# Will this change to a Trainium2 kernel pass its check?

The kernel runs 3 model parts in a row (gemma1b, dsv2, olmo1) on the 8 cores of one Trainium2 chip. It is written with Tile and Bass and kept as a source tree under src/, which a build step joins into one file. The check builds it, runs it in the instruction-level simulator with the race detector on, and compares the outputs with a reference. The source before the change passes.

## The change

~~~diff
--- a/src/common/leave.py
+++ b/src/common/leave.py
@@ -1,10 +1,10 @@
 from src.common.arena import half
-def rows(nc, s, banks, ident, src, tokens, tiles, out, first=()):
+def rows(nc, s, banks, ident, src, tokens, tiles, out, first=(), each=8):
     pe, act, dve = s.pe, s.act, s.dve
     for line, count in first:
         nc.tensor.wait_ge(line.sem, count)
-    for g, at in enumerate(range(0, tiles, 8)):
-        n = min(8, tiles - at)
+    for g, at in enumerate(range(0, tiles, each)):
+        n = min(each, tiles - at)
         for k in range(n):
             last = nc.tensor.transpose(half(banks[g])[:tokens, 128 * k : 128 * k + 128], src(at + k), ident[:, :])
         full = pe.up(last)
--- a/src/dsv2/output.py
+++ b/src/dsv2/output.py
@@ -3,9 +3,9 @@
 from src.dsv2.config import OWN, SPLIT
 HALF = 128 * SPLIT
 def rows(env, m, half, every, place):
-    c, bank, nat = env.c, env.banks[2 + half], (m.nat0, m.nat1)[half]
-    with env.lanes.section("dsv2.rows", [m.y1t, c.ident, nat, bank]) as s:
-        leave.rows(env.nc, s, [bank], c.ident, lambda k: m.y1t[:, SPLIT * half + k, :], OWN, SPLIT, nat)
+    c, banks, nat = env.c, env.banks[2:4], (m.nat0, m.nat1)[half]
+    with env.lanes.section("dsv2.rows", [m.y1t, c.ident, nat, *banks]) as s:
+        leave.rows(env.nc, s, banks, c.ident, lambda k: m.y1t[:, SPLIT * half + k, :], OWN, SPLIT, nat, each=SPLIT // 2)
     env.nc.scalar.dma_start(place(every[half])(0), nat[:OWN, :])
 def buffers(env):
     return [env.nc.dram_tensor(f"y1_all{half}", [8 * OWN, HALF], BF16) for half in range(2)]
--- a/src/olmo1/plan.py
+++ b/src/olmo1/plan.py
@@ -14,6 +14,7 @@
     "rs": (A + 20704, [128, 8], F32),
     "h": (A + 20512, [128, 16, 6], BF16),
     "hall": (A + 13280, [128, 8, 16, 6], BF16),
+    "hp": (A + 17504, [128, 16, 48], BF16),
     "qk": (A + 14816, [128, 192], BF16),
     "turned": (A + 15200, [128, 192], F32),
     "qr": (A + 15968, [128, 192], BF16),
--- a/src/olmo1/token.py
+++ b/src/olmo1/token.py
@@ -2,15 +2,16 @@
 from src.olmo1.config import HEADS, PAIRS, SEQS, TILES
 def run(env, m):
     nc, lanes, c, b = env.nc, env.lanes, env.c, env.banks
-    uses = [m.hall, m.wq, m.wk, m.wv, m.qk, m.turned, m.qr, m.vt, m.prod, c.turn64, c.gain, *b[:3]]
+    uses = [m.hall, m.hp, m.wq, m.wk, m.wv, m.qk, m.turned, m.qr, m.vt, m.prod, c.turn64, c.gain, *b[:3]]
     with lanes.section("olmo.token", uses) as s:
         pe, act, dve = s.pe, s.act, s.dve
+        nc.tensor.wait_ge(dve.sem, dve.up(nc.vector.tensor_copy(m.hp[:].rearrange("p n (c t) -> p c n t", c=8), m.hall[:])))
         for i, w in enumerate((m.wq, m.wk, m.wv)):
             bank = b[0] if i < 2 else b[1]
             for h in range(HEADS):
                 at = PAIRS * (i % 2) + SEQS * h
                 for k in range(TILES):
-                    last = nc.tensor.matmul(bank[:, at : at + SEQS], w[:, k, 128 * h : 128 * h + 128], m.hall[:, :, k, :], start=k == 0, stop=k == TILES - 1)
+                    last = nc.tensor.matmul(bank[:, at : at + SEQS], w[:, k, 128 * h : 128 * h + 128], m.hp[:, k, :], start=k == 0, stop=k == TILES - 1)
             if i:
                 full = pe.up(last)
             if i == 1:
--- a/src/schedule.py
+++ b/src/schedule.py
@@ -113,7 +113,7 @@
         r.gather(3, d.y0a[:, FOLDED:, :])
         d_latent.run(env, d)
         r.gather(4, d.lat[:])
-        stream.sent(env.lanes, [g.pause])
+        stream.sent(env.lanes)
         stream.gate()
         stream.run([load] for load in lifts[1:3])
         nc.scalar.preload_act_table_set(GELU)
@@ -147,7 +147,7 @@
         d_attn_out.run(env, d, True)
         r.gather(4, d.h2b0[:])
         r.gather(5, d.h2b1[:])
-        stream.sent(env.lanes, [g.pause, g.pause, g.pause])
+        stream.sent(env.lanes, [g.pause, g.pause])
         env.nc.scalar.preload_act_table_set(SILU)
         d_ffn.lift(env, d)
 def dsv2_ffn(env, d, g, o):
@@ -155,7 +155,7 @@
     stream.gate()
     stream.run(d_layer.lower_loads(env, d))
     more = o_layer.loads(env, o)
-    stream.run((more["k"][:2], more["k"][2:]))
+    stream.run((more["k"][:1], more["k"][1:2]))
     env.nc.scalar.preload_act_table_set(LOG_EXP)
     g_fold.start(env, g, True)
     d_ffn.pack_more(env, d)
@@ -176,7 +176,7 @@
         env.stream.run((more["qkv"][:1], more["qkv"][1:]))
         g_output.own(env, g, y0)
         r.to_rank0(6, g.nat[:48, :], g_output.place(y0))
-        d_ffn.lift_piece(env, d, 3, 6)
+        d_ffn.lift_piece(env, d, 3, 5)
         nc.scalar.preload_act_table_set(LOG_EXP)
         d_fold.first(env, d)
         o_cache.run(env, o, 0)
@@ -185,15 +185,19 @@
         o_entry.finish(env, o)
         r.gather(1, o.h[:])
         r.scatter(5, d.y1t[:, :, 0:6].rearrange("p (s n) t -> p s n t", s=8))
-        env.stream.sent(env.lanes)
+        env.stream.sent(env.lanes, [g.pause, g.pause])
         env.stream.gate()
-        env.stream.run((more["v"], more["wo"]))
+        env.stream.run((more["k"][2:], more["v"], more["wo"]))
         o_scores.prepare(env, o)
+        nc.scalar.preload_act_table_set(SILU)
+        d_ffn.lift_piece(env, d, 5, 6)
+        nc.scalar.preload_act_table_set(LOG_EXP)
+        d_ffn.lower_piece(env, d, 0, 4)
+        o_token.run(env, o)
+        d_ffn.lower_piece(env, d, 4, 9)
+        r.scatter(3, d.partb0[:])
         o_cache.run(env, o, 2)
         o_cache.run(env, o, 3)
-        d_ffn.lower_piece(env, d, 0, 9)
-        o_token.run(env, o)
-        r.scatter(3, d.partb0[:])
         d_ffn.lower_piece(env, d, 9, 14, o_scores.products(env, o, each=4))
         o_scores.weights(env, o)
         d_ffn.lower_piece(env, d, 14, 16)
~~~

## Review

The change touches src/schedule.py, src/olmo1/token.py, src/olmo1/plan.py, src/dsv2/output.py and src/common/leave.py. What order of sections, gathers and gates does src/schedule.py give in lines 95 to 174?

~~~text
$ cat -n src/schedule.py | sed -n '95,174p'
95	    d_ffn.prepare(env, d.gate0, d.gate1, d.up0)
96	    d_keys.prepare(env, d)
97	    keys = d_layer.fold_kv(env, d, lambda i: range(3 * i - 12, 3 * i - 9) if i >= 4 else ())
98	    queries = d_layer.fold_q(env, d, lambda i: (i - 2,) if 2 <= i < 8 else range(6, 9) if i == 8 else ())
99	    g_ffn.first(env, g, keys, queries)
100	def dsv2_attention(env, d, g, o):
101	    nc, tc, stream = env.nc, env.tc, env.stream
102	    lifts = d_layer.lift_loads(env, d)
103	    with Round(tc, [g.sumsa0[:], g.sumsa1[:], d.yall0[:], d.yall1[:], d.latall[:]]) as r:
104	        r.scatter(0, g.parta0[:])
105	        r.scatter(1, g.parta1[:])
106	        stream.sent(env.lanes)
107	        stream.gate()
108	        stream.batch(lifts[0])
109	        g_ffn.lift_piece(env, g, 0, 4)
110	        nc.scalar.preload_act_table_set(LOG_EXP)
111	        g_fold.run(env, g, False, d.y0a)
112	        r.gather(2, d.y0a[:, :FOLDED, :])
113	        r.gather(3, d.y0a[:, FOLDED:, :])
114	        d_latent.run(env, d)
115	        r.gather(4, d.lat[:])
116	        stream.sent(env.lanes, [g.pause])
117	        stream.gate()
118	        stream.run([load] for load in lifts[1:3])
119	        nc.scalar.preload_act_table_set(GELU)
120	        g_ffn.lift_piece(env, g, 4, 7, banks=(3, 4, 6))
121	        d_ffn.prepare(env, d.up1)
122	        d_ffn.prepare_lower(env, d)
123	        stream.batch(lifts[3])
124	        nc.scalar.preload_act_table_set(LOG_EXP)
125	        d_queries.squares(env, d)
126	        d_queries.products(env, d, 0)
127	        d_queries.products(env, d, 1)
128	        d_queries.turn(env, d)
129	        d_keys.rotary(env, d)
130	        d_keys.run(env, d)
131	    env.nc.gpsimd.tensor_copy(env.c.y0t[:, :, :OWN], d.y0a[:])
132	    d_scores.run(env, d)
133	def dsv2_out(env, d, g, o):
134	    stream = env.stream
135	    with Round(env.tc, [d.sumsx[:], d.sums0[:], d.sums1[:], d.hall2a[:], d.hall2b0[:], d.hall2b1[:], g.sumsb[:]]) as r:
136	        d_mix.start(env, d)
137	        r.scatter(0, d.partx[:])
138	        d_mix.products(env, d, 0)
139	        r.scatter(1, d.part0[:])
140	        d_mix.products(env, d, 1)
141	        r.scatter(2, d.part1[:])
142	        g_ffn.lower_piece(env, g, 0, 4)
143	        d_attn_out.run(env, d, False)
144	        r.gather(3, d.h2a[:])
145	        g_ffn.lower_piece(env, g, 4, 9)
146	        r.scatter(6, g.partb[:])
147	        d_attn_out.run(env, d, True)
148	        r.gather(4, d.h2b0[:])
149	        r.gather(5, d.h2b1[:])
150	        stream.sent(env.lanes, [g.pause, g.pause, g.pause])
151	        env.nc.scalar.preload_act_table_set(SILU)
152	        d_ffn.lift(env, d)
153	def dsv2_ffn(env, d, g, o):
154	    stream = env.stream
155	    stream.gate()
156	    stream.run(d_layer.lower_loads(env, d))
157	    more = o_layer.loads(env, o)
158	    stream.run((more["k"][:2], more["k"][2:]))
159	    env.nc.scalar.preload_act_table_set(LOG_EXP)
160	    g_fold.start(env, g, True)
161	    d_ffn.pack_more(env, d)
162	    g_fold.finish(env, g, True, env.c.y0t)
163	    env.nc.scalar.preload_act_table_set(SILU)
164	    d_ffn.lift_piece(env, d, 0, 3, split=SPLIT)
165	    d_ffn.lower(env, d)
166	    g_output.rows(env, g)
167	def tail(env, g, d, o, outs):
168	    nc, tc = env.nc, env.tc
169	    y0, y1 = g_output.buffer(env), d_output.buffers(env)
170	    into = [d.sumsa[:], o.hall[:], o.mixall[:], d.sumsb0[:], d.sumsb1[:], o.res[:], y0[:], y1[0][:], y1[1][:], o.rows[:]]
171	    with Round(tc, into) as r:
172	        r.scatter(0, d.parta[:])
173	        env.stream.sent(env.lanes)
174	        env.stream.gate()
~~~

Which sections follow in src/schedule.py after line 174, up to the end of the OLMo token part?

~~~text
$ cat -n src/schedule.py | sed -n '175,254p'
175	        more = o_layer.loads(env, o)
176	        env.stream.run((more["qkv"][:1], more["qkv"][1:]))
177	        g_output.own(env, g, y0)
178	        r.to_rank0(6, g.nat[:48, :], g_output.place(y0))
179	        d_ffn.lift_piece(env, d, 3, 6)
180	        nc.scalar.preload_act_table_set(LOG_EXP)
181	        d_fold.first(env, d)
182	        o_cache.run(env, o, 0)
183	        o_entry.start(env, o, d.y1t)
184	        o_cache.run(env, o, 1)
185	        o_entry.finish(env, o)
186	        r.gather(1, o.h[:])
187	        r.scatter(5, d.y1t[:, :, 0:6].rearrange("p (s n) t -> p s n t", s=8))
188	        env.stream.sent(env.lanes)
189	        env.stream.gate()
190	        env.stream.run((more["v"], more["wo"]))
191	        o_scores.prepare(env, o)
192	        o_cache.run(env, o, 2)
193	        o_cache.run(env, o, 3)
194	        d_ffn.lower_piece(env, d, 0, 9)
195	        o_token.run(env, o)
196	        r.scatter(3, d.partb0[:])
197	        d_ffn.lower_piece(env, d, 9, 14, o_scores.products(env, o, each=4))
198	        o_scores.weights(env, o)
199	        d_ffn.lower_piece(env, d, 14, 16)
200	        r.scatter(4, d.partb1[:])
201	        o_scores.flip(env, o)
202	        o_mix.run(env, o)
203	        r.gather(2, o.mix[:])
204	        on_rank0(tc, lambda: g_output.store(env, y0, outs[0], after=r.last_send()))
205	        d_fold.second(env, d, 0)
206	        d_output.rows(env, d, 0, y1, g_output.place)
207	        r.to_rank0(7, d.nat0[:32, :], g_output.place(y1[0]))
208	        on_rank0(tc, lambda: d_output.store(env, y1, 0, outs[1]))
209	        d_fold.second(env, d, 1)
210	        d_output.rows(env, d, 1, y1, g_output.place)
211	        r.to_rank0(8, d.nat1[:32, :], g_output.place(y1[1]))
212	        o_output.project(env, o)
213	        r.to_rank0(9, o.y[:48, :], o_output.place(o.rows))
214	        on_rank0(tc, lambda: (o_output.store_own(env, o, outs[2]), d_output.store(env, y1, 1, outs[1]), o_output.store(env, o, outs[2])))
~~~

Where does src/olmo1/plan.py place its tiles, and which of them lie in the bytes from A + 17504 on?

~~~text
$ cat -n src/olmo1/plan.py | sed -n '1,80p'
1	from src.common.arena import BF16, F32, WEIGHT as W, WORK as A
2	TABLE = {
3	    **{f"k{i}": (W + 71424 + 6144 * i, [128, 24, 128], BF16) for i in range(4)},
4	    "v": (W + 46848, [128, 96, 128], BF16),
5	    "wq": (W + 96000, [128, 16, 256], BF16),
6	    "wk": (W + 104192, [128, 16, 256], BF16),
7	    "wv": (W + 138752, [128, 16, 256], BF16),
8	    "wo0": (W + 112384, [128, 8, 256], BF16),
9	    "wo1": (W + 146944, [128, 8, 256], BF16),
10	    "mean": (A + 3264, [128, 6], F32),
11	    "cen": (A + 2496, [128, 16, 6], F32),
12	    "cg": (A + 2880, [128, 16, 6], F32),
13	    "sq": (A + 20320, [128, 16, 6], BF16),
14	    "rs": (A + 20704, [128, 8], F32),
15	    "h": (A + 20512, [128, 16, 6], BF16),
16	    "hall": (A + 13280, [128, 8, 16, 6], BF16),
17	    "qk": (A + 14816, [128, 192], BF16),
18	    "turned": (A + 15200, [128, 192], F32),
19	    "qr": (A + 15968, [128, 192], BF16),
20	    "vt": (A + 16352, [128, 96], F32),
21	    "prod": (A + 16736, [128, 96], F32),
22	    "s": (A + 17120, [128, 96], F32),
23	    "st": (A + 17504, [128, 16], F32),
24	    "p": (A + 17568, [128, 128], BF16),
25	    "inv": (A + 17824, [128, 96], F32),
26	    "ps": (A + 11520, [128, 128], BF16),
27	    "pt": (A + 11776, [128, 2, 96], BF16),
28	    "new": (A + 18528, [128, 128], F32),
29	    "t": (A + 19040, [128, 96], F32),
30	    "mix": (A + 19424, [128, 2, 48], BF16),
31	    "mixall": (A + 52256, [128, 8, 2, 48], BF16),
32	    "res": (A + 30400, [128, 8, 2, 6], BF16),
33	    "yt": (A + 30592, [128, 96], BF16),
34	    "rows": (A + 7424, [128, 1792], BF16),
35	    "y": (A + 31296, [128, 256], BF16),
36	}
~~~

In src/schedule.py o_scores.prepare stands before o_token, and in src/olmo1/plan.py hp covers A + 17504 to A + 19040 (16 x 48 x 2 = 1536 bytes), the bytes of st, p, inv and new. What does src/olmo1/token.py wait for, and which tiles does it write?

~~~text
$ cat -n src/olmo1/token.py | sed -n '1,60p'
1	from src.common.consts import ALU
2	from src.olmo1.config import HEADS, PAIRS, SEQS, TILES
3	def run(env, m):
4	    nc, lanes, c, b = env.nc, env.lanes, env.c, env.banks
5	    uses = [m.hall, m.wq, m.wk, m.wv, m.qk, m.turned, m.qr, m.vt, m.prod, c.turn64, c.gain, *b[:3]]
6	    with lanes.section("olmo.token", uses) as s:
7	        pe, act, dve = s.pe, s.act, s.dve
8	        for i, w in enumerate((m.wq, m.wk, m.wv)):
9	            bank = b[0] if i < 2 else b[1]
10	            for h in range(HEADS):
11	                at = PAIRS * (i % 2) + SEQS * h
12	                for k in range(TILES):
13	                    last = nc.tensor.matmul(bank[:, at : at + SEQS], w[:, k, 128 * h : 128 * h + 128], m.hall[:, :, k, :], start=k == 0, stop=k == TILES - 1)
14	            if i:
15	                full = pe.up(last)
16	            if i == 1:
17	                nc.scalar.wait_ge(pe.sem, full)
18	                qk = act.up(nc.scalar.copy(m.qk[:], b[0][:, : 2 * PAIRS]))
19	        nc.tensor.wait_ge(act.sem, qk)
20	        swapped = pe.up(nc.tensor.matmul(b[2][:, : 2 * PAIRS], c.turn64[:, :], m.qk[:, :], start=True, stop=True))
21	        nc.scalar.wait_ge(pe.sem, full)
22	        act.up(nc.scalar.copy(m.vt[:], b[1][:, :PAIRS]))
23	        nc.vector.wait_ge(pe.sem, swapped)
24	        t = dve.up(nc.vector.tensor_scalar(m.turned[:], b[2][:, : 2 * PAIRS], c.gain[:, 93:94], None, ALU.mult))
25	        nc.vector.wait_ge(act.sem, qk)
26	        nc.vector.wait_ge(dve.sem, t)
27	        t = dve.up(nc.vector.scalar_tensor_tensor(m.qr[:], b[0][:, : 2 * PAIRS], c.gain[:, 92:93], m.turned[:], ALU.mult, ALU.add))
28	        nc.vector.wait_ge(dve.sem, t)
29	        dve.up(nc.vector.tensor_tensor(m.prod[:], m.qr[:, :PAIRS], m.qr[:, PAIRS:], ALU.mult))
~~~

Which tiles does o_scores.prepare write before o_token runs, and does it touch st, p, inv or new?

~~~text
$ cat -n src/olmo1/scores.py | sed -n '1,80p'
1	from concourse import mybir
2	from src.common.arena import half
3	from src.common.consts import ACT, ALU
4	from src.olmo1.config import CHUNK, HALF, PAIRS, SCALE, SEQS, cached
5	def products(env, m, each=3):
6	    nc, c, b = env.nc, env.c, env.banks
7	    keys = (m.k0, m.k1, m.k2, m.k3)
8	    def steps(s):
9	        for _ in range(12):
10	            yield
11	        nc.tensor.matmul(b[3][:PAIRS, 0:1], m.prod[:, :], c.ones32[:, :], start=True, stop=True)
12	        for pair in range(PAIRS):
13	            chunk, at = divmod(cached(pair), CHUNK)
14	            last = nc.tensor.matmul(b[0][:, pair : pair + 1], keys[chunk][:, at, :], m.qr[:, pair : pair + 1], start=True, stop=True)
15	            if pair % each == each - 1 and pair < PAIRS - 1:
16	                yield
17	        nc.vector.wait_ge(s.pe.sem, s.pe.up(last))
18	        copied = s.dve.up(nc.vector.tensor_copy(m.s[:], b[0][:, :PAIRS]))
19	        for _ in range(5):
20	            yield
21	        nc.tensor.wait_ge(s.dve.sem, copied)
22	        done = s.pe.up(nc.tensor.transpose(b[1][:PAIRS, :128], m.s[:, :], c.ident32[:, :]))
23	        s.free(s.pe, done, b[1], b[3])
24	    return (*keys, m.qr, m.s, m.prod, c.ident32, c.ones32, b[0], b[1], b[3]), steps
25	def weights(env, m):
26	    nc, b = env.nc, env.banks
27	    with env.lanes.section("olmo.weights", [m.st, m.p, m.ps, m.new, b[1], b[3]]) as s:
28	        act, dve = s.act, s.dve
29	        st = lambda i: m.st[:PAIRS, i : i + 1]
30	        a = dve.up(nc.vector.reduce_max(st(0), b[1][:PAIRS, :128], axis=mybir.AxisListType.X))
31	        nc.vector.wait_ge(dve.sem, a)
32	        a = dve.up(nc.vector.tensor_tensor(st(1), st(0), b[3][:PAIRS, 0:1], ALU.max))
33	        nc.vector.wait_ge(dve.sem, a)
34	        a = dve.up(nc.vector.tensor_scalar(st(2), st(1), -SCALE, None, ALU.mult))
35	        nc.scalar.wait_ge(dve.sem, a)
36	        act.up(nc.scalar.activation(m.p[:PAIRS, :], b[1][:PAIRS, :128], ACT.Exp, bias=st(2), scale=SCALE))
37	        e = act.up(nc.scalar.activation(st(3), b[3][:PAIRS, 0:1], ACT.Exp, bias=st(2), scale=SCALE))
38	        nc.vector.wait_ge(act.sem, e)
39	        dve.up(nc.vector.tensor_copy(m.ps[:PAIRS, HALF:], m.p[:PAIRS, :HALF]))
40	        dve.up(nc.vector.tensor_copy(m.ps[:PAIRS, :HALF], m.p[:PAIRS, HALF:]))
41	        dve.up(nc.vector.tensor_copy(m.new[:PAIRS, :], st(3).to_broadcast([PAIRS, 128])))
42	def prepare(env, m):
43	    env.nc.gpsimd.memset(m.pt[:], 0.0)
44	def flip(env, m):
45	    nc, c, b = env.nc, env.c, env.banks
46	    with env.lanes.section("olmo.flip", [m.p, m.ps, m.pt, m.new, c.ident, c.ident32, c.ones, b[2], b[4], b[6]]) as s:
47	        pe, act, dve = s.pe, s.act, s.dve
48	        flipped = pe.up(nc.tensor.transpose(half(b[2])[:, :PAIRS], m.p[:PAIRS, :], c.ident[:PAIRS, :PAIRS]))
49	        flopped = pe.up(nc.tensor.transpose(half(b[6])[:, :PAIRS], m.ps[:PAIRS, :], c.ident[:PAIRS, :PAIRS]))
50	        nc.tensor.matmul(b[4][:, :PAIRS], m.new[:PAIRS, :], c.ident32[:PAIRS, :PAIRS], start=True, stop=True)
51	        nc.vector.wait_ge(pe.sem, flipped)
52	        nc.scalar.wait_ge(pe.sem, flopped)
53	        for h in range(2):
54	            rows, cols = slice(64 * h, 64 * h + 64), slice(SEQS * h, SEQS * h + SEQS)
55	            plain = dve.up(nc.vector.tensor_copy(m.pt[rows, h, cols], half(b[2])[rows, cols]))
56	            other = act.up(nc.scalar.copy(m.pt[rows, 1 - h, cols], half(b[6])[rows, cols]))
57	        nc.tensor.wait_ge(dve.sem, plain)
58	        nc.tensor.wait_ge(act.sem, other)
59	        for j in range(2):
60	            last = nc.tensor.matmul(b[4][:, 128 : 128 + PAIRS], c.ones[:, :], m.pt[:, j, :], start=j == 0, stop=j == 1)
61	        pe.up(last)
~~~

How do sent, gate, run and batch of the weight stream wait, count and issue loads?

~~~text
$ cat -n src/common/stream.py | sed -n '1,35p'
1	class Stream:
2	    DEPTH = 8
3	    def __init__(self, tc):
4	        self.tc, self.turn = tc, 0
5	        self.sems = [tc.alloc_semaphore(f"stream{i}") for i in range(self.DEPTH)]
6	        self.left, self.ticks, self.need = tc.alloc_semaphore("left"), 0, 0
7	    def sent(self, lanes, pause=()):
8	        with lanes.section("sent", list(pause[:1])) as s:
9	            s.pool.up(self.tc.nc.gpsimd.nop())
10	            for t in pause:
11	                self.tc.nc.gpsimd.wait_ge(s.pool.sem, s.pool.n)
12	                s.pool.up(self.tc.nc.gpsimd.memset(t[:], 0.0))
13	            self.tc.nc.gpsimd.nop().then_inc(self.left, 1)
14	        self.ticks += 1
15	    def gate(self):
16	        self.need = self.ticks
17	    def batch(self, *loads, queue=None):
18	        queue = queue or self.tc.nc.sync
19	        sem = self.sems[self.turn % self.DEPTH]
20	        loads = list(loads)
21	        tensors = list({id(load[0]): load[0] for load in loads}.values())
22	        with self.tc.tile_critical(name=f"load{self.turn}", done={(sem, 16 * len(loads)): [t[:] for t in tensors]}):
23	            if self.need:
24	                queue.wait_ge(self.left, self.need)
25	                self.need = 0
26	            for tensor, source, *dst in loads:
27	                queue.dma_start(dst[0] if dst else tensor[:], source).then_inc(sem, 16)
28	        self.turn += 1
29	    def run(self, batches):
30	        for loads in batches:
31	            self.batch(*loads)
32	def pieces(tensor, source, cuts, dst=None):
33	    dst = tensor[:] if dst is None else dst
34	    edges = [0, *cuts, source.shape[1]]
35	    return [(tensor, source[:, a:z, :], dst[:, a:z, :]) for a, z in zip(edges, edges[1:])]
~~~

Which tiles does src/gemma1b/plan.py place, where is pause, and which tiles share its bytes?

~~~text
$ cat -n src/gemma1b/plan.py | sed -n '1,68p'
1	from src.common.arena import BF16, CONST, F32, WEIGHT as W, WORK as A
2	TABLE = {
3	    "wk0": (W, [128, 4, 256], BF16),
4	    "wk1": (W + 2048, [128, 5, 256], BF16),
5	    "wv": (W + 4608, [128, 9, 256], BF16),
6	    "wq": (W + 9216, [128, 9, 256], BF16),
7	    "wo": (W + 13824, [128, 2, 1152], BF16),
8	    "gate": (W + 22080, [128, 9, 864], BF16),
9	    "up0": (W + 37632, [128, 4, 864], BF16),
10	    "up1": (W + 44544, [128, 5, 864], BF16),
11	    "down0": (W + 53184, [128, 7, 640], BF16),
12	    "down1": (W + 62144, [128, 7, 512], BF16),
13	    "xo": (A, [128, 1152], BF16),
14	    "xt": (A + 2304, [128, 9, 48], F32),
15	    "sq": (A + 4032, [128, 9, 48], BF16),
16	    "xg": (A + 4896, [128, 9, 48], F32),
17	    "rs": (A + 49600, [128, 48], F32),
18	    "kprod": (A + 6624, [128, 4, 48], F32),
19	    "ksq": (A + 7392, [128, 2, 48], BF16),
20	    "krs": (A + 7584, [128, 48], F32),
21	    "kvo": (A + 7776, [128, 4, 48], BF16),
22	    "kvall": (A + 8160, [128, 8, 4, 48], BF16),
23	    "xgo": (A + 11232, [128, 9, 48], BF16),
24	    "xq": (W + 69312, [128, 2, 1152], BF16),
25	    "sqq": (W + 73920, [128, 9, 192], BF16),
26	    "xgq": (A + 20544, [128, 9, 192], BF16),
27	    "vt": (A + 47008, [128, 2, 384], BF16),
28	    "v": (A + 43168, [128, 3, 256], BF16),
29	    "qprod": (A + 15168, [128, 4, 192], F32),
30	    "qsq": (A + 18240, [128, 2, 192], BF16),
31	    "rq": (A + 19008, [128, 2], F32),
32	    "rs2": (A + 19072, [128, 48], F32),
33	    "pause": (W + 79744, [128, 1024], BF16),
34	    "qt": (A + 19776, [128, 2, 192], BF16),
35	    "sm": (A + 20544, [128, 2, 384], F32),
36	    "p": (A + 23616, [128, 2, 384], BF16),
37	    "inv": (A + 25152, [128, 192], F32),
38	    "qraw": (A + 25920, [128, 2, 192], F32),
39	    "kraw": (A + 27456, [128, 2, 48], F32),
40	    "pt": (A + 28224, [128, 3, 192], BF16),
41	    "st": (A + 29376, [128, 16], F32),
42	    "mix": (A + 29440, [128, 2, 192], BF16),
43	    "yhead0": (A + 15168, [128, 8, 5, 24], BF16),
44	    "yhead1": (A + 17088, [128, 8, 4, 24], BF16),
45	    "ysums0": (A + 49792, [128, 8, 5, 24], BF16),
46	    "ysums1": (A + 51712, [128, 8, 4, 24], BF16),
47	    "t": (A + 30208, [128, 9, 48], F32),
48	    "h20": (A + 31936, [128, 5, 32], BF16),
49	    "h21": (A + 32256, [128, 4, 32], BF16),
50	    "h2c": (A + 32512, [128, 9, 16], BF16),
51	    "x1": (A + 45280, [128, 9, 32], F32),
52	    "x1b": (CONST + 1920, [128, 9, 16], F32),
53	    "hall0": (A + 32800, [128, 8, 5, 32], BF16),
54	    "hall1": (A + 35360, [128, 8, 4, 32], BF16),
55	    "hallc": (A + 37408, [128, 8, 9, 16], BF16),
56	    "act": (A, [128, 3, 256], F32),
57	    "hida": (A + 3072, [128, 7, 256], BF16),
58	    "hidb": (A + 52096, [128, 7, 128], BF16),
59	    "parta0": (A + 6912, [128, 8, 5, 32], BF16),
60	    "parta1": (A + 9472, [128, 8, 4, 32], BF16),
61	    "partb": (A, [128, 8, 9, 16], BF16),
62	    "sumsa0": (A + 20544, [128, 8, 5, 32], BF16),
63	    "sumsa1": (A + 23104, [128, 8, 4, 32], BF16),
64	    "sumsb": (A + 49792, [128, 8, 9, 16], BF16),
65	    "fold": (A + 11520, [128, 9, 32], F32),
66	    "fsq": (A + 12672, [128, 9, 32], BF16),
67	    "nat": (A + 20736, [128, 1152], BF16),
68	}
~~~

pause at W + 79744 to 81792 (1024 x 2 bytes) lies inside k1, W + 77568 to 83712 (71424 + 6144, then 24 x 128 x 2). How does src/olmo1/cache.py read k0 to k3, and which engines and tiles take part?

~~~text
$ cat -n src/olmo1/cache.py | sed -n '1,25p'
1	from src.common.arena import half
2	from src.olmo1.config import CHUNK, HALF
3	BANKS = ((0, 1, 2), (3, 4, 0), (1, 2, 3), (4, 0, 1))
4	def run(env, m, chunk):
5	    nc, c, b = env.nc, env.c, [env.banks[i] for i in BANKS[chunk]]
6	    keys = (m.k0, m.k1, m.k2, m.k3)[chunk]
7	    with env.lanes.section("olmo.cache", [keys, c.ident, *b]) as s:
8	        pe, act, dve = s.pe, s.act, s.dve
9	        freed = []
10	        for g, at in enumerate(range(0, CHUNK, 8)):
11	            bank = half(b[g % len(b)])
12	            if g >= len(b):
13	                line, count = freed[g - len(b)]
14	                nc.tensor.wait_ge(line.sem, count)
15	            for i in range(8):
16	                end = nc.tensor.transpose(bank[:, 128 * i : 128 * i + 128], keys[:, at + i, :], c.ident[:, :])
17	            full = pe.up(end)
18	            order = lambda ap, names: ap.rearrange(f"p ({names} s) -> p b j h s", b=4, j=2, h=2, s=HALF)
19	            dst, got = order(keys[:, at : at + 8, :].rearrange("p n e -> p (n e)"), "b h j"), order(bank[:, :], "b j h")
20	            if (g + chunk) % 2:
21	                nc.vector.wait_ge(pe.sem, full)
22	                freed.append((dve, dve.up(nc.vector.tensor_copy(dst, got))))
23	            else:
24	                nc.scalar.wait_ge(pe.sem, full)
25	                freed.append((act, act.up(nc.scalar.copy(dst, got))))
~~~

Which loads does o_layer.loads list under k, v, wo and qkv, given that the change cuts the k list differently?

~~~text
$ cat -n src/olmo1/layer.py | sed -n '1,12p'
1	from src.olmo1.config import CHUNK
2	def loads(env, m):
3	    rows = lambda name: env.ins["olmo1_" + name].rearrange("(k p) n -> p k n", p=128)
4	    cache = lambda name: env.ins["olmo1_" + name].rearrange("b h (s j) e -> (h s) b (j e)", j=2)
5	    wide = lambda t: t[:].rearrange("p (b x) e -> p b (x e)", x=2)
6	    k, wo = cache("k_past"), rows("w_o")
7	    return {
8	        "k": [(t, k[:, CHUNK // 2 * i : CHUNK // 2 * (i + 1), :], wide(t)) for i, t in enumerate((m.k0, m.k1, m.k2, m.k3))],
9	        "qkv": [(m.wq, rows("w_q")), (m.wk, rows("w_k")), (m.wv, rows("w_v"))],
10	        "v": [(m.v, cache("v_past"), wide(m.v))],
11	        "wo": [(m.wo0, wo[:, 0:8, :]), (m.wo1, wo[:, 8:16, :])],
12	    }
~~~

The load lists are clear, and tail memsets pause after k1 is loaded. Which lines in lib/concourse define a check of a read against the tensor that last wrote the bytes in SBUF or PSUM?

~~~text
$ grep -rnE '(read|reads|reading).*(unwritten|other tensor|another tensor|last wrote|no longer|different tensor|never written|killed|not written)|overlap.kill' lib/concourse
(library or docs, not printed)
~~~

The grep pointed to lib/concourse/bass_interp_rust.pyi line 462, a read check that is on by default. What does it compare, and per byte or per tensor?

~~~text
$ cat -n lib/concourse/bass_interp_rust.pyi | sed -n '445,485p'
(library or docs, not printed)
~~~

bass_interp_rust.pyi lines 461 to 465 answered: with the check on, as by default, reading bytes that are unwritten or were last written by another tensor raises; the stub describes the off setting as meant for runs that do not test data values. Which key rows does products take, that is what are CHUNK, PAIRS and cached in src/olmo1/config.py, and do they reach rows 8 to 16 of k1?

~~~text
$ cat -n src/olmo1/config.py | sed -n '1,10p'
1	WIDTH, TILES, OWN, SEQS = 2048, 16, 6, 48
2	HEADS, HEAD, PAST = 2, 128, 128
3	PAIRS = HEADS * SEQS
4	CHUNK = 24
5	HALF = PAST // 2
6	SCALE = 0.088388348
7	def cached(pair):
8	    h, col = divmod(pair, SEQS)
9	    core, token = divmod(col, OWN)
10	    return (8 * token + core) * HEADS + h
~~~

CHUNK is 24, and cached spans 96 rows. The open hazard that decides is pause over k1. How does the check on the changed kernel end?

## Verdict

1. The change adds two g.pause memsets to the sent in tail, moves k2 and k3 behind that gate, packs hall into hp, splits a lift piece and gives output rows two banks.
2. hp covers A+17504 to A+19040, the bytes of st, p, inv and new. weights writes st, p and new after o_token, hp is in uses, and token.py orders PE behind the DVE copy. Closed.
3. pause is W+79744 to W+81792. k1 is W+77568 to W+83712. Until now pause was written at lines 86, 116 and 150, before the k loads of line 158.
4. Now k1 is loaded in dsv2_ffn and rearranged in place by o_cache.run(1), and the memsets follow. k1 is not reloaded; k[2:] is k2 and k3.
5. scores.py line 14 then reads all 24 rows of k1; bytes 2176 to 4224 were last written through g.pause. With its read check on, as by default, the simulator raises on a read of bytes that another tensor wrote last (bass_interp_rust.pyi lines 461 to 465). It fires as a bad read.

Forecast: bad read.

## The check

~~~text
tile_stack_gemma1b_dsv2_olmo1.py: 48 modules, 1986 lines
E   concourse.bass_interp.WorkerFailure: Worker process crashed during simulation: 1 (exit code 1), 2 (exit code 1), 3 (exit code 1), 4 (exit code 1), 5 (exit code 1), 6 (exit code 1), 7 (exit code 1), 8 (exit code 1)
E   Worker 1 raised RuntimeError: Attempt to read data for sbuf tensor timed_kernel/olmo_k1_248 (id: 161) accessed memory that's potentially conflicting with
E     - timed_kernel/gemma_pause_141 (debug: Some(OpDebugInfo(OpDebugInfoData { op_name: None, tensorizer_id: None, filename: Some("tile_stack_gemma1b_dsv2_olmo1.py"), lineno: Some(22), bass_funcname: Some("common_arena__Arena.lay"), kernel_name: Some("test_tile_stack_gemma1b_dsv2_olmo1:timed_kernel"), 
E    [len(self.mem_ids) = 209]
E   caused by RuntimeError: in instruction I-3327: OpDebugInfo(OpDebugInfoData { op_name: None, tensorizer_id: None, filename: Some("tile_stack_gemma1b_dsv2_olmo1.py"), lineno: Some(87), bass_funcname: Some("common_order__Engine.__getattr__.<locals>.call"), kernel_name: Some("test_tile_stack_gemma1b_dsv2_olmo1:timed_kernel"), 
E   (The other workers' errors are in this exception's `raised`, and on stderr.)
1 failed
~~~

## Finding the cause

The message names olmo_k1 read over bytes of gemma_pause. k2 at W + 83712 to 89856 is loaded only after the tail gate. What do the lines around the sent of line 86 in src/schedule.py load and read, if pause moves into k2?

~~~text
$ cat -n src/schedule.py | sed -n '40,99p'
40	    d = env.arena.lay("dsv2", d_plan.TABLE)
41	    o = env.arena.lay("olmo", o_plan.TABLE)
42	    t = setup.place(nc, env.arena)
43	    with tc.manual_schedule():
44	        gemma_attention(env, g, d, t)
45	        gemma_ffn(env, g, d)
46	        dsv2_attention(env, d, g, o)
47	        dsv2_out(env, d, g, o)
48	        dsv2_ffn(env, d, g, o)
49	        tail(env, g, d, o, outs)
50	def gemma_attention(env, g, d, t):
51	    nc, tc, stream = env.nc, env.tc, env.stream
52	    wk0, wk1, wq, wv, wo = g_layer.attention_loads(env, g)
53	    nc.scalar.preload_act_table_set(LOG_EXP)
54	    pid = nc.sync.partition_id()
55	    norm, *gains = setup.first_gains(env.ins, t)
56	    for loads in ([norm], [wk0], [wk1], gains):
57	        stream.batch(*loads, queue=nc.scalar)
58	    rows = g_entry.own_rows(env.ins, g, pid), g_entry.query_rows(env.ins, g, pid)
59	    stream.run(([rows[0]], setup.own_angles(env.ins, t, pid), [wv], [rows[1]], [wq], setup.query_angles(env.ins, env.c, t, pid)))
60	    setup.identity(nc, env.lanes, env.c, t)
61	    with Round(tc, [g.kvall[:], g.ysums0[:], g.ysums1[:], g.hall0[:], g.hall1[:], g.hallc[:]]) as r:
62	        g_entry.own(env, g, t)
63	        setup.fill_gains(nc, env.lanes, env.arena, env.c, t)
64	        setup.fill_own(nc, env.lanes, env.arena, env.c, t)
65	        g_keys.run(env, g, t)
66	        r.gather(0, g.kvo[:])
67	        stream.sent(env.lanes)
68	        stream.gate()
69	        lifts = g_layer.lift_loads(env, g)
70	        stream.run(([wo], [lifts[0]], [lifts[1]]))
71	        setup.fill_queries(nc, env.lanes, env.arena, env.c, t)
72	        setup.mask(nc, env.lanes, env.c, t)
73	        g_queries.run(env, g)
74	        g_entry.residual(env, g)
75	        g_scores.run(env, g)
76	        setup.load_rest(nc, env.ins, env.c, t)
77	        g_mix.run(env, g)
78	        r.scatter(1, g.yhead0[:])
79	        r.scatter(2, g.yhead1[:])
80	        stream.sent(env.lanes)
81	        stream.gate()
82	        stream.batch(lifts[2])
83	        g_attn_out.run(env, g)
84	        r.gather(3, g.h20[:])
85	        r.gather(4, g.h21[:])
86	        stream.sent(env.lanes, [g.pause])
87	        r.gather(5, g.h2c[:])
88	        setup.fill_rest(nc, env.lanes, env.arena, env.c, t)
89	def gemma_ffn(env, g, d):
90	    stream = env.stream
91	    stream.gate()
92	    down0, down1 = g_layer.lower_loads(env, g)
93	    more = d_layer.attention_loads(env, d)
94	    stream.run(([more["w_kv"]], down0, down1, [more["w_q"]], [more["w_lift"]], more["w_o"]))
95	    d_ffn.prepare(env, d.gate0, d.gate1, d.up0)
96	    d_keys.prepare(env, d)
97	    keys = d_layer.fold_kv(env, d, lambda i: range(3 * i - 12, 3 * i - 9) if i >= 4 else ())
98	    queries = d_layer.fold_q(env, d, lambda i: (i - 2,) if 2 <= i < 8 else range(6, 9) if i == 8 else ())
99	    g_ffn.first(env, g, keys, queries)
~~~

Line 86 writes pause, and line 94 loads w_kv after it. How does src/dsv2/layer.py load wkv, W + 69312 to 87744, and where is it read?

~~~text
$ cat -n src/dsv2/layer.py | sed -n '1,49p'
1	from src.common.consts import ACT, ALU, gain
2	from src.common.stream import pieces
3	from src.dsv2.config import GEMMA_TILES as G, TILES
4	def rows(env, name):
5	    return env.ins["dsv2_" + name].rearrange("(k p) n -> p k n", p=128)
6	def attention_loads(env, m):
7	    loads = {name: (w, rows(env, name)) for w, name in ((m.wkv, "w_kv"), (m.wq, "w_q"), (m.lift, "w_lift"))}
8	    loads["w_o"] = pieces(m.wo, rows(env, "w_o"), (1,))
9	    return loads
10	def _fold(nc, s, m, c, w, k, freed, parts):
11	    g = lambda k: gain(c, "dsv2_g_a")[:, k : k + 1]
12	    if k + G < TILES:
13	        term = m.wtmp[:, k % 2, : w.shape[2]]
14	        if k - 2 in freed:
15	            nc.scalar.wait_ge(s.dve.sem, freed[k - 2])
16	        nc.vector.wait_ge(s.act.sem, s.act.up(nc.scalar.activation(term, w[:, k + G, :], ACT.Copy, scale=g(k + G))))
17	    for to, columns in parts:
18	        if k + G < TILES:
19	            ins = nc.vector.scalar_tensor_tensor(to, columns(w[:, k, :]), g(k), columns(term), ALU.mult, ALU.add)
20	        else:
21	            ins = nc.vector.tensor_scalar(to, columns(w[:, k, :]), g(k), None, ALU.mult)
22	        freed[k] = s.dve.up(ins)
23	def fold_kv(env, m, tiles):
24	    freed = {}
25	    def work(s, i):
26	        for k in tiles(i):
27	            rotary = m.wkr[:, k, :].rearrange("p (r e) -> p r e", r=2), lambda ap: ap[:, 512:576].unsqueeze(1).to_broadcast([128, 2, 64])
28	            _fold(env.nc, s, m, env.c, m.wkv, k, freed, [(m.wkv[:, k, :512], lambda ap: ap[:, :512]), rotary])
29	    return (m.wkv, m.wkr, m.wtmp, env.c.gain), work
30	def fold_q(env, m, tiles):
31	    freed = {}
32	    heads = lambda ap: ap.rearrange("p (h e) -> p h e", h=2)
33	    def work(s, i):
34	        for k in tiles(i):
35	            rotary = heads(m.wqr[:, k, :]), lambda ap: heads(ap)[:, :, 128:192]
36	            _fold(env.nc, s, m, env.c, m.wq, k, freed, [(heads(m.wq[:, k, :])[:, :, :128], lambda ap: heads(ap)[:, :, :128]), rotary])
37	    return (m.wq, m.wqr, m.wtmp, env.c.gain), work
38	def lift_loads(env, m):
39	    out = []
40	    for name, tensors in (("w_gate", (m.gate0, m.gate1)), ("w_up", (m.up0, m.up1))):
41	        for i, t in enumerate(tensors):
42	            out.append((t, rows(env, name)[:, 8 * i : 8 * i + 8, :], t[:, : 8 * 684].rearrange("p (k n) -> p k n", k=8)))
43	    return out
44	def lower_loads(env, m):
45	    out = []
46	    for i, t in enumerate((m.down0, m.down1)):
47	        down = env.ins["dsv2_w_down"][:, 1024 * i : 1024 * i + 1024]
48	        out.append([(t, down[:640, :].rearrange("(k p) n -> p k n", p=128), t[:, :5, :]), (t, down[640:, :], t[:44, 5, :])])
49	    return out
~~~

src/dsv2/layer.py line 7 pairs m.wkv with w_kv, which line 94 of src/schedule.py loads. Does any table or plan in src outside those read place a tensor in W between 83712 and 85760?

~~~text
$ grep -rnE 'WEIGHT|lay\(|W \+ (7|8|9)[0-9]{4}' src
src/olmo1/plan.py:1:from src.common.arena import BF16, F32, WEIGHT as W, WORK as A
src/olmo1/plan.py:3:    **{f"k{i}": (W + 71424 + 6144 * i, [128, 24, 128], BF16) for i in range(4)},
src/olmo1/plan.py:5:    "wq": (W + 96000, [128, 16, 256], BF16),
src/gemma1b/plan.py:1:from src.common.arena import BF16, CONST, F32, WEIGHT as W, WORK as A
src/gemma1b/plan.py:25:    "sqq": (W + 73920, [128, 9, 192], BF16),
src/gemma1b/plan.py:33:    "pause": (W + 79744, [128, 1024], BF16),
src/schedule.py:39:    g = env.arena.lay("gemma", g_plan.TABLE)
src/schedule.py:40:    d = env.arena.lay("dsv2", d_plan.TABLE)
src/schedule.py:41:    o = env.arena.lay("olmo", o_plan.TABLE)
src/common/arena.py:4:CONST, WORK, WEIGHT, END = 0, 7616, 61696, 212800
src/common/arena.py:12:    def lay(self, prefix, table):
src/common/setup.py:3:from src.common.arena import BF16, F32, WEIGHT, half
src/common/setup.py:7:AT = WEIGHT + 138752
src/common/setup.py:24:    t = arena.lay("setup", TEMPS)
src/common/env.py:11:        self.c = self.arena.lay("const", consts.TABLE)
src/dsv2/plan.py:1:from src.common.arena import BF16, CONST, F32, WEIGHT as W, WORK as A
src/dsv2/plan.py:4:    "wq": (W + 87744, [128, 16, 384], BF16),
~~~

The lines answered: wkv is loaded at line 94, after the sent of line 86; fold_kv is its user there. The listing of W places shows wq of dsv2 from 87744 on, so W + 83712 to 85760 is shared by wkv and k2 alone among the tables read. Does the kernel pass with pause there?

The check stops in a read of olmo_k1 on bytes last written through gemma_pause. pause was at W+79744 to W+81792, inside k1 at W+77568 to W+83712. Line 158 of the changed src/schedule.py loads k1, o_cache.run(env, o, 1) rearranges it in place, and then the changed sent of line 188, now with [g.pause, g.pause], zeroes these bytes on GpSimd. Nothing loads k1 again, and products in src/olmo1/scores.py reads it. Before the change the last memset of pause stood in dsv2_out, ahead of every load of k. The change also moves the load of k2 and k3 behind tail's second gate, so bytes of k2, W+83712 to W+89856, hold no key yet while the memsets run, and the later load writes the whole of k2.

~~~diff
--- a/src/gemma1b/plan.py
+++ b/src/gemma1b/plan.py
@@ -30,7 +30,7 @@
     "qsq": (A + 18240, [128, 2, 192], BF16),
     "rq": (A + 19008, [128, 2], F32),
     "rs2": (A + 19072, [128, 48], F32),
-    "pause": (W + 79744, [128, 1024], BF16),
+    "pause": (W + 83712, [128, 1024], BF16),
     "qt": (A + 19776, [128, 2, 192], BF16),
     "sm": (A + 20544, [128, 2, 384], F32),
     "p": (A + 23616, [128, 2, 384], BF16),
~~~

The kernel likely passes: in tail the memsets end before the load of k2 rewrites their bytes, k0 and k1 keep their rearranged keys, and in the earlier phases pause still lies inside wkv, as it did before.

~~~text
tile_stack_gemma1b_dsv2_olmo1.py: 48 modules, 1986 lines
Relative error of output 0 in the simulator: 5.159e-03
Relative error of output 1 in the simulator: 6.776e-03
Relative error of output 2 in the simulator: 7.658e-03
1 passed
~~~

## Why

In the changed src/schedule.py, tail's second sent zeroes g.pause twice, after k1 has been loaded in dsv2_ffn and rearranged in place by o_cache.run(env, o, 1). In src/gemma1b/plan.py pause lay at W + 79744 to W + 81792, inside k1, and nothing loaded k1 again before products in src/olmo1/scores.py. The check stopped at a read of olmo_k1 that it called potentially conflicting with gemma_pause. Moving pause alone to W + 83712, inside k2, whose load the change had put behind that sent's gate, made the run pass.

In these runs, the kernel failed when pause, lying inside k1, was written between k1's load and its last read, and held when each pause write came before the load of the key tile that shared its bytes.

Read before the verdict: src/schedule.py:95-174, src/schedule.py:175-254, src/olmo1/plan.py:1-80, src/olmo1/token.py:1-60, src/olmo1/scores.py:1-80, src/common/stream.py:1-35, src/gemma1b/plan.py:1-68, src/olmo1/cache.py:1-25, src/olmo1/layer.py:1-12, lib/concourse/bass_interp_rust.pyi:445-485, src/olmo1/config.py:1-10.
